# Will this change to a Trainium2 kernel pass its check?

The kernel runs 3 model parts in a row (ditl, santa, persimmon) on the 8 cores of one Trainium2 chip. It is written with Tile and Bass and kept as a source tree under src/, which a build step joins into one file. The check builds it, runs it in the instruction-level simulator with the race detector on, and compares the outputs with a reference. The source before the change passes.

## The change

~~~diff
--- a/src/common/linear.py
+++ b/src/common/linear.py
@@ -33,8 +33,8 @@
             if arrivals:
                 exchange.read(env, arrivals, product)
     return ps
-def add_blocks(env, banks, name, n):
-    ps, recv = banks.next([P, n]), env[name][:].rearrange("p r k t -> p r (k t)")
+def add_blocks(env, banks, name, n, out=None):
+    ps, recv = banks.next([P, n]) if out is None else out, env[name][:].rearrange("p r k t -> p r (k t)")
     for r in range(CORES):
         product = env.nc.tensor.matmul(ps[:], lhsT=env["ident"][:], rhs=recv[:, r, :], start=r == 0, stop=r == CORES - 1)
         exchange.read(env, name, product)
--- a/src/ditl/mlp.py
+++ b/src/ditl/mlp.py
@@ -17,17 +17,29 @@
         yield from line.product(ps, K, pair, g.cols, [w(), h()], [hid(), bias], "scalar", evacuate, f"d_h_{g.name}")
 def down(env, banks, g):
     env.take(f"d_part_{g.name}")
+    part = lambda ks: env[f"d_part_{g.name}"][:, :, ks, :]
     weight, act = lambda k, m: env["d_w_down"][:, k, m * P : (m + 1) * P], lambda k: env[f"d_hid_{g.name}"][:, k, :]
     def evacuate(m, ps):
         copy = env.nc.scalar.copy if m % 2 else env.nc.vector.tensor_copy
         copy(env[f"d_part_{g.name}"][:, :, m, :], ps[:].rearrange("p (r t) -> p r t", r=CORES))
         env.loom.side("act" if m % 2 else "dve", 0.15 + g.cols / 1000)
+        if g.name == "b" and m == K // 2 - 1:
+            exchange.scatter_columns(env, "d_parts_b0", part(slice(0, K // 2)))
     yield from features_by_tokens(env, banks, weight, M, range(K), act, g.cols, evacuate)
-    exchange.scatter_columns(env, f"d_parts_{g.name}", env[f"d_part_{g.name}"][:])
+    if g.name == "b":
+        exchange.scatter_columns(env, "d_parts_b1", part(slice(K // 2, K)))
+    else:
+        exchange.scatter_columns(env, f"d_parts_{g.name}", part(slice(0, K)))
 def finish(env, banks, pool, g):
     n, x, y = g.own, env["d_xf"][:, :, g.mine], env.take(f"d_y_{g.name}")
-    yield PE(CORES * K * n / 1950)
-    ps = add_blocks(env, banks, f"d_parts_{g.name}", K * n)
+    if g.name == "b":
+        ps = banks.next([P, K * n])
+        for half in range(2):
+            yield PE(CORES * K * n / 3900)
+            add_blocks(env, banks, f"d_parts_b{half}", K * n // 2, ps[:, half * K * n // 2 : (half + 1) * K * n // 2])
+    else:
+        yield PE(CORES * K * n / 1950)
+        ps = add_blocks(env, banks, f"d_parts_{g.name}", K * n)
     yield DVE(1.1)
     modulation.add_gated(env, y[:], x, ps[:].rearrange("p (k t) -> p k t", k=K), n, 5)
 def write(env, banks, g, i):
--- a/src/ditl/plan.py
+++ b/src/ditl/plan.py
@@ -48,7 +48,8 @@
     ("d_mixed_b", (48, 8, 128), BF16, "start", "d.out.b", 154080),
     ("d_hid_b", (P, 4, 384), BF16, "d.down.a", "d.fin.a", 191840),
     ("d_part_b", (P, 8, 8, 48), BF16, "d.down.a", "d.down.b", 165536),
-    ("d_parts_b", (P, 8, 8, 48), BF16, "d.out.b", "d.fin.b", 129824),
+    ("d_parts_b0", (P, 8, 4, 48), BF16, "d.out.b", "d.fin.b", 129824),
+    ("d_parts_b1", (P, 8, 4, 48), BF16, "d.out.b", "d.fin.b", 132896),
     ("d_y_b", (P, 8, 48), BF16, "d.fin.b", "s.up.a", 65536),
     ("d_xn_c", (P, 2, 1024), BF16, "start", "start", 43008),
     ("d_xr_b", (P, 8, 48), BF16, "d.out.b", "d.out.b", 51200),
--- a/src/traffic.py
+++ b/src/traffic.py
@@ -1,7 +1,7 @@
 GROUPS = (
     ("d_mod_rows",),
     ("d_mixed_a", "d_mixed_b", "d_mixed_c", "d_h_a", "d_h_b"),
-    ("d_h_c", "d_parts_a", "d_parts_b", "s_h1_a", "s_kv_in_a"),
+    ("d_h_c", "d_parts_a", "d_parts_b0", "d_parts_b1", "s_h1_a", "s_kv_in_a"),
     ("d_parts_c", "s_h1_b", "s_kv_in_b", "s_mixed_a"),
     ("s_mixed_b", "s_h_a"),
     ("s_h_b",),
~~~

## Review

The change splits d_parts_b into d_parts_b0 and d_parts_b1. This search asks which lines of src/ name d_parts or d_part_, and where the two names are placed or counted.

~~~text
$ grep -rnE 'd_part|scatter_columns|add_blocks' src
src/ditl/mlp.py:5:from src.common.linear import add_blocks, features_by_tokens
src/ditl/mlp.py:19:    env.take(f"d_part_{g.name}")
src/ditl/mlp.py:23:        copy(env[f"d_part_{g.name}"][:, :, m, :], ps[:].rearrange("p (r t) -> p r t", r=CORES))
src/ditl/mlp.py:26:    exchange.scatter_columns(env, f"d_parts_{g.name}", env[f"d_part_{g.name}"][:])
src/ditl/mlp.py:30:    ps = add_blocks(env, banks, f"d_parts_{g.name}", K * n)
src/ditl/plan.py:44:    ("d_part_a", (P, 8, 8, 48), BF16, "d.down.a", "d.fin.a", 171680),
src/ditl/plan.py:45:    ("d_parts_a", (P, 8, 8, 48), BF16, "d.out.b", "d.fin.a", 122912),
src/ditl/plan.py:50:    ("d_part_b", (P, 8, 8, 48), BF16, "d.down.a", "d.down.b", 165536),
src/ditl/plan.py:51:    ("d_parts_b", (P, 8, 8, 48), BF16, "d.out.b", "d.fin.b", 129824),
src/ditl/plan.py:62:    ("d_part_c", (P, 8, 8, 32), BF16, "d.fin.a", "d.fin.b", 182176),
src/ditl/plan.py:63:    ("d_parts_c", (P, 8, 8, 32), BF16, "d.fin.a", "d.fin.b", 186272),
src/traffic.py:4:    ("d_h_c", "d_parts_a", "d_parts_b", "s_h1_a", "s_kv_in_a"),
src/traffic.py:5:    ("d_parts_c", "s_h1_b", "s_kv_in_b", "s_mixed_a"),
src/common/linear.py:36:def add_blocks(env, banks, name, n):
src/common/exchange.py:69:def scatter_columns(env, name, send):
src/santa/mlp.py:6:from src.common.linear import accumulating, add_blocks
src/santa/mlp.py:33:            exchange.scatter_columns(env, f"s_parts_{j}a", env[_part(j)][:, :, : K // 2, :])
src/santa/mlp.py:35:        exchange.scatter_columns(env, f"s_parts_{j}b", env[_part(j)][:, :, K // 2 :, :])
src/santa/mlp.py:37:        exchange.scatter_columns(env, f"s_parts_{j}", env[_part(j)][:])
src/santa/mlp.py:51:        ps = add_blocks(env, banks, f"s_parts_{j}{part}", (hi - lo) * OWN)
~~~

The search showed the DiT users in src/ditl/mlp.py, the placements in src/ditl/plan.py, the groups in src/traffic.py and a split scatter already in src/santa/mlp.py. How do read, scatter_columns and their semaphores work in src/common/exchange.py?

~~~text
$ cat -n src/common/exchange.py | sed -n '1,80p'
1	from concourse import mybir
2	from concourse.kernels.custom_comms.operand import DstId, remote_transfer
3	from concourse.libnrt import ArmIdentity
4	from concourse.replica_groups import get_dma_mask_from_physical
5	from src.common.geometry import CORES
6	EVERY_CORE = [list(range(8))]
7	STREAMS = 2
8	ARMS = 128
9	AT = {arm.logical: arm.pa for arm in (ArmIdentity(k, n=ARMS) for k in range(ARMS))}
10	class Traffic:
11	    def __init__(self, env, groups):
12	        self.env, self.groups, self.at, self.open, self.sends = env, groups, -1, {}, {}
13	        self._open_next()
14	    def _open_next(self):
15	        self.at += 1
16	        if self.at == len(self.groups):
17	            return
18	        tiles = {name: self.env.arena.take(name) for name in self.groups[self.at]}
19	        outs, stream = [tile[:] for tile in tiles.values()], self.at % STREAMS
20	        self.guard = self.env.tc.collective(replica_groups=EVERY_CORE, shared_outs=outs, sems=len(tiles), stream=stream)
21	        self.handle = self.guard.__enter__()
22	        self.open = dict(zip(tiles, zip(tiles.values(), self.handle.sems)))
23	    def send(self, name, view, src, sizes, **form):
24	        assert name in self.open, f"{name} is sent, but open are {[*self.open]}"
25	        dst, arrived = self.open.pop(name)
26	        self.env.live[name] = dst
27	        inc = self.handle.remote_dma_broadcast_einops(view(dst) if view else dst[:], src, remote_sem=arrived, sizes=sizes or None, **form)
28	        self.sends[name] = self.handle.last_trigger.ins.name
29	        self.handle.wait_inc(arrived, inc, acquire=[dst[:]])
30	        self.close_if_sent()
31	    def close_if_sent(self):
32	        if not self.open:
33	            self.guard.__exit__(None, None, None)
34	            self._open_next()
35	def _engines(arm):
36	    first = AT[arm.logical - arm.logical % CORES]
37	    return get_dma_mask_from_physical(arm.pa.phys, first.phys), first
38	def to_first(env, name, pieces, store, engine=None):
39	    traffic = env.traffic
40	    assert name in traffic.open, f"{name} is sent, but open are {[*traffic.open]}"
41	    dst, arrived = traffic.open.pop(name)
42	    env.live[name] = dst
43	    total = sum(_engines(ArmIdentity(AT[r].phys, n=ARMS))[0].bit_count() for r in range(CORES))
44	    queue = engine or env.nc.gpsimd
45	    for arm in env.tc.SwitchCoreId([*dict.fromkeys((mybir.EngineType.Pool, queue.engine))], n=ARMS):
46	        (mask, first), rank = _engines(arm), arm.logical % CORES
47	        to = [DstId(rid=first.rid, pnc=first.pnc)]
48	        engines = [1 << b for b in range(16) if mask >> b & 1]
49	        sends = [
50	            remote_transfer(dst_ids=to, dma_engine_mask=sum(engines[i :: len(pieces)]), remote_sem=arrived.sem, src=src, dst=view(dst, rank))
51	            for i, (view, src) in enumerate(pieces)
52	        ]
53	        traffic.handle.remote_dma_fused(sends)
54	        if rank == 0:
55	            traffic.handle.wait_inc(arrived, total, acquire=[dst[:]])
56	            store(queue, dst)
57	    traffic.close_if_sent()
58	def read(env, name, instruction):
59	    why = "the arrivals' semaphore covers this core's own share"
60	    env.tc.declare_no_dep(instruction.ins, env.traffic.sends[name], reason=why)
61	def gather(env, name, src, pattern, view=None, **sizes):
62	    env.traffic.send(name, view, src, sizes, repeat=pattern)
63	def scatter(env, name, src, pattern="R p S f -> S p R f", view=None, **sizes):
64	    env.traffic.send(name, view, src, sizes, rearrange=pattern)
65	def _flat(ap):
66	    return ap.rearrange("p r k t -> p r (k t)")
67	def gather_columns(env, name, own):
68	    gather(env, name, own.rearrange("p k t -> p (k t)"), "R p f -> S p R f", view=lambda tile: _flat(tile[:]))
69	def scatter_columns(env, name, send):
70	    scatter(env, name, _flat(send), view=lambda tile: _flat(tile[:]))
~~~

The search placed d_parts_b at 129824 in src/ditl/plan.py line 51. Which other tiles in that plan lie near bytes 129824 to 135968, and in which stages?

~~~text
$ cat -n src/ditl/plan.py | sed -n '1,80p'
1	from src.common.arena import Region
2	from src.common.env import BF16, F32
3	from src.common.geometry import P
4	TABLE = (
5	    ("d_rows", (P, 128), BF16, "start", "start", 42016),
6	    ("d_cols", (P, 32), F32, "start", "d.out.c", 74560),
7	    ("d_eps", (P, 1), F32, "start", "start", 42816),
8	    ("d_cond", (8, 128), BF16, "start", "start", 42272),
9	    ("d_silu", (P, 8), BF16, "start", "start", 42784),
10	    ("d_mod_rows", (48, 128), F32, "start", "d.mod", 16384),
11	    ("d_b_mod", (6, 128), BF16, "start", "start", 42528),
12	    ("d_mod_own", (6, 128), F32, "start", "start", 41504),
13	    ("d_mod", (P, 8, 6), F32, "d.mod", "d.fin.b", 153888),
14	    ("d_mod_bf", (P, 48), BF16, "d.mod", "d.attn.b", 38912),
15	    ("d_gain", (P, 16), F32, "d.mod", "d.out.c", 74496),
16	    ("d_bias", (P, 8), F32, "d.mod", "d.down.b", 122880),
17	    ("d_pick", (P, 16), BF16, "start", "d.mod", 16896),
18	    ("d_xf", (P, 8, 128), F32, "d.mod", "d.fin.b", 139552),
19	    ("d_h1", (P, 8, 1024), BF16, "start", "d.attn.a", 122912),
20	    ("d_w_mod", (P, 8, 768), BF16, "start", "start", 16928),
21	    ("d_w_qkv", (P, 8, 3, 128), BF16, "start", "d.attn.a", 156128),
22	    ("d_w_o", (P, 8, 1024), BF16, "d.mod", "d.out.c", 163968),
23	    ("d_w_up", (P, 8, 512), BF16, "d.mod", "d.down.b", 65536),
24	    ("d_w_down", (P, 4, 1024), BF16, "d.mod", "d.down.b", 88576),
25	    ("d_q0", (P, 1024), BF16, "start", "d.attn.b", 47104),
26	    ("d_q1", (P, 1024), BF16, "start", "d.attn.b", 49152),
27	    ("d_k0", (P, 1024), BF16, "start", "d.attn.b", 190368),
28	    ("d_k1", (P, 1024), BF16, "start", "d.attn.b", 83968),
29	    ("d_v", (P, 8, 2, 65), BF16, "start", "d.attn.b", 86016),
30	    ("d_x0", (P, 1024), BF16, "start", "d.mod", 0),
31	    ("d_x1", (P, 1024), BF16, "start", "d.mod", 2048),
32	    ("d_x2", (P, 1024), BF16, "start", "d.mod", 4096),
33	    ("d_x3", (P, 1024), BF16, "start", "d.mod", 6144),
34	    ("d_x4", (P, 1024), BF16, "start", "d.mod", 8192),
35	    ("d_x5", (P, 1024), BF16, "start", "d.mod", 10240),
36	    ("d_x6", (P, 1024), BF16, "start", "d.mod", 12288),
37	    ("d_x7", (P, 1024), BF16, "start", "d.mod", 14336),
38	    ("d_xn_a", (P, 3, 1024), BF16, "start", "start", 29216),
39	    ("d_mixed_a", (48, 8, 128), BF16, "start", "d.out.a", 74688),
40	    ("d_xr_a", (P, 8, 48), BF16, "d.out.a", "d.out.b", 138272),
41	    ("d_ht_a", (P, 8, 48), BF16, "d.out.a", "d.out.b", 137504),
42	    ("d_h_a", (P, 8, 8, 48), BF16, "start", "d.out.c", 184224),
43	    ("d_hid_a", (P, 4, 384), BF16, "d.out.b", "d.down.a", 77312),
44	    ("d_part_a", (P, 8, 8, 48), BF16, "d.down.a", "d.fin.a", 171680),
45	    ("d_parts_a", (P, 8, 8, 48), BF16, "d.out.b", "d.fin.a", 122912),
46	    ("d_y_a", (P, 8, 48), BF16, "d.fin.a", "s.up.a", 195168),
47	    ("d_xn_b", (P, 3, 1024), BF16, "start", "start", 35360),
48	    ("d_mixed_b", (48, 8, 128), BF16, "start", "d.out.b", 154080),
49	    ("d_hid_b", (P, 4, 384), BF16, "d.down.a", "d.fin.a", 191840),
50	    ("d_part_b", (P, 8, 8, 48), BF16, "d.down.a", "d.down.b", 165536),
51	    ("d_parts_b", (P, 8, 8, 48), BF16, "d.out.b", "d.fin.b", 129824),
52	    ("d_y_b", (P, 8, 48), BF16, "d.fin.b", "s.up.a", 65536),
53	    ("d_xn_c", (P, 2, 1024), BF16, "start", "start", 43008),
54	    ("d_xr_b", (P, 8, 48), BF16, "d.out.b", "d.out.b", 51200),
55	    ("d_ht_b", (P, 8, 48), BF16, "d.out.b", "d.out.c", 51968),
56	    ("d_h_b", (P, 8, 8, 48), BF16, "start", "d.fin.a", 143648),
57	    ("d_xr_c", (P, 8, 32), BF16, "d.out.b", "d.out.c", 52736),
58	    ("d_ht_c", (P, 8, 32), BF16, "d.out.b", "d.out.c", 53248),
59	    ("d_h_c", (P, 8, 8, 32), BF16, "d.out.b", "d.down.b", 149792),
60	    ("d_mixed_c", (32, 8, 128), BF16, "start", "d.out.c", 182176),
61	    ("d_hid_c", (P, 4, 256), BF16, "d.fin.a", "d.down.b", 96768),
62	    ("d_part_c", (P, 8, 8, 32), BF16, "d.fin.a", "d.fin.b", 182176),
63	    ("d_parts_c", (P, 8, 8, 32), BF16, "d.fin.a", "d.fin.b", 186272),
64	    ("d_y_c", (P, 8, 32), BF16, "d.fin.b", "s.up.b", 104960),
65	    ("d_yrows0", (48, 1024), BF16, "s.up.a", "s.up.b", 102912),
66	    ("d_yrows1", (48, 1024), BF16, "s.up.a", "s.up.a", 44544),
67	    ("d_every0", (P, 3, 1024), BF16, "s.out.b", "s.up.b", 48768),
68	    ("d_every1", (P, 3, 1024), BF16, "s.out.b", "s.up.b", 54912),
69	    ("d_every2", (P, 2, 1024), BF16, "s.out.b", "s.down.5", 32768),
70	    ("d_mrow0", (P, 3, 128), BF16, "start", "d.attn.b", 119296),
71	    ("d_mrow1", (P, 3, 128), BF16, "start", "d.attn.b", 120064),
72	    ("d_v_bias", (P, 128), BF16, "d.mod", "d.attn.a", 73728),
73	    ("d_probe", (1, 1), BF16, "d.down.a", "d.down.a", 204544),
74	    ("d_mt_a", (P, 8, 48), BF16, "d.out.a", "d.out.b", 73728),
75	    ("d_mt_b", (P, 8, 48), BF16, "d.out.b", "d.out.b", 54016),
76	    ("d_mt_c", (P, 8, 32), BF16, "d.out.b", "d.out.c", 54784),
77	    ("d_gated", (P, 8, 48), F32, "d.out.a", "d.fin.b", 135968),
78	    ("d_w0", (P, 8, 384), BF16, "d.mod", "d.attn.b", 39040),
79	    ("d_w1", (P, 8, 384), BF16, "d.mod", "d.attn.b", 57600),
80	    ("d_w2", (P, 8, 384), BF16, "d.mod", "d.attn.b", 32768),
~~~

exchange.py lines 20 to 22 pair each name with one semaphore of its guard and plan.py puts d_parts_b at 129824 for 8*8*48*2 = 6144 bytes, up to 135968 where d_gated begins. 129824 + 8*4*48*2 = 132896 and 132896 + 3072 = 135968, so the halves fill d_parts_b's old bytes. How do features_by_tokens and add_blocks in src/common/linear.py use the banks, the PE yields and the start flags?

~~~text
$ cat -n src/common/linear.py | sed -n '1,70p'
1	from src.common import exchange
2	from src.common.geometry import CORES, P
3	COLUMN = 1 / 1950
4	LEAST = 0.026
5	GRAIN = 0.5
6	def cost(matmuls, columns):
7	    return matmuls * max(LEAST, columns * COLUMN + 0.002)
8	def accumulate(env, ps, pairs):
9	    for _ in accumulating(env, ps, len(pairs), lambda i: pairs[i], 0):
10	        pass
11	def accumulating(env, ps, n, pair, columns, arrivals=None):
12	    traced = 0.0
13	    for i in range(n):
14	        lhsT, rhs = pair(i)
15	        product = env.nc.tensor.matmul(ps, lhsT=lhsT, rhs=rhs, start=i == 0, stop=i == n - 1)
16	        if arrivals:
17	            exchange.read(env, arrivals, product)
18	        traced += cost(1, columns)
19	        if traced >= GRAIN and i < n - 1:
20	            yield traced
21	            traced = 0.0
22	    yield traced
23	def features_by_tokens(env, banks, weight, k_tiles, m_tiles, act, cols, evacuate):
24	    for m in m_tiles:
25	        ps = banks.next([P, cols])
26	        yield from accumulating(env, ps[:], k_tiles, lambda k: (weight(k, m), act(k)), cols)
27	        evacuate(m, ps)
28	def few_tokens(env, banks, weight, k_tiles, m_tiles, act, n, arrivals=None):
29	    ps = banks.next([P, m_tiles, n])
30	    for m in range(m_tiles):
31	        for k in range(k_tiles):
32	            product = env.nc.tensor.matmul(ps[:, m, :], lhsT=weight(k, m), rhs=act(k), start=k == 0, stop=k == k_tiles - 1)
33	            if arrivals:
34	                exchange.read(env, arrivals, product)
35	    return ps
36	def add_blocks(env, banks, name, n):
37	    ps, recv = banks.next([P, n]), env[name][:].rearrange("p r k t -> p r (k t)")
38	    for r in range(CORES):
39	        product = env.nc.tensor.matmul(ps[:], lhsT=env["ident"][:], rhs=recv[:, r, :], start=r == 0, stop=r == CORES - 1)
40	        exchange.read(env, name, product)
41	    return ps
~~~

linear.py line 37 takes one bank per add_blocks, and the change writes two groups into one bank. Open so far: bank reuse during the added yield, start flags in a shared bank. The plan table names stages such as d.down.a, d.down.b, d.fin.a and d.fin.b. Which lines of src/ hold STAGES, the finish tasks and the waits?

~~~text
$ grep -rnE 'd_mlp|finish\(|loom\.until|STAGES|Banks\(|d_fin|\.fin\b|"d\.parts|banks=|ROLES' src
src/ditl/mlp.py:27:def finish(env, banks, pool, g):
src/ditl/plan.py:13:    ("d_mod", (P, 8, 6), F32, "d.mod", "d.fin.b", 153888),
src/ditl/plan.py:18:    ("d_xf", (P, 8, 128), F32, "d.mod", "d.fin.b", 139552),
src/ditl/plan.py:44:    ("d_part_a", (P, 8, 8, 48), BF16, "d.down.a", "d.fin.a", 171680),
src/ditl/plan.py:45:    ("d_parts_a", (P, 8, 8, 48), BF16, "d.out.b", "d.fin.a", 122912),
src/ditl/plan.py:46:    ("d_y_a", (P, 8, 48), BF16, "d.fin.a", "s.up.a", 195168),
src/ditl/plan.py:49:    ("d_hid_b", (P, 4, 384), BF16, "d.down.a", "d.fin.a", 191840),
src/ditl/plan.py:51:    ("d_parts_b", (P, 8, 8, 48), BF16, "d.out.b", "d.fin.b", 129824),
src/ditl/plan.py:52:    ("d_y_b", (P, 8, 48), BF16, "d.fin.b", "s.up.a", 65536),
src/ditl/plan.py:56:    ("d_h_b", (P, 8, 8, 48), BF16, "start", "d.fin.a", 143648),
src/ditl/plan.py:61:    ("d_hid_c", (P, 4, 256), BF16, "d.fin.a", "d.down.b", 96768),
src/ditl/plan.py:62:    ("d_part_c", (P, 8, 8, 32), BF16, "d.fin.a", "d.fin.b", 182176),
src/ditl/plan.py:63:    ("d_parts_c", (P, 8, 8, 32), BF16, "d.fin.a", "d.fin.b", 186272),
src/ditl/plan.py:64:    ("d_y_c", (P, 8, 32), BF16, "d.fin.b", "s.up.b", 104960),
src/ditl/plan.py:77:    ("d_gated", (P, 8, 48), F32, "d.out.a", "d.fin.b", 135968),
src/ditl/run.py:10:from src.ditl import mlp as d_mlp
src/ditl/run.py:71:    p.env.loom.until("d.attn.a" if name == "a" else "d.attn")
src/ditl/run.py:85:        loom.later("d.up.a", d_mlp.up(env, roles["wide"], p.plain, p.d["a"]), after=("d.h.a", 8))
src/ditl/run.py:87:        loom.until("d.out.a")
src/ditl/run.py:89:        loom.until("d.out.b")
src/ditl/run.py:91:        loom.until("d.out.c", "d.up.a")
src/ditl/run.py:99:            loom.later(f"d.up.{name}", d_mlp.up(env, wide, p.plain if name == "b" else p.line, p.d[name]), after=(f"d.h.{name}", 8))
src/ditl/run.py:100:        loom.later(f"d.down.{name}", d_mlp.down(env, wide, p.d[name]), after=(f"d.up.{name}", 0))
src/ditl/run.py:101:    loom.until("d.down.a")
src/main.py:19:        arena = Arena(tc, stack, schedule.regions(), schedule.STAGES)
src/schedule.py:14:STAGES = (
src/schedule.py:15:    "start", "d.mod", "d.attn.a", "d.out.a", "d.attn.b", "d.out.b", "d.attn.c", "d.out.c", "d.down.a", "d.fin.a", "d.down.b",
src/schedule.py:16:    "d.fin.b", "s.attn.a", "s.out.a", "s.attn.b", "s.out.b", "s.up.a", "s.up.b", "s.down.5", "p.qkv", "p.attn", "p.out", "s.down.2", "end",
src/schedule.py:29:    yield "d.fin.a", lambda: santa.enter(p, "a")
src/schedule.py:30:    yield "d.down.b", lambda: loom.until("d.down.c")
src/schedule.py:31:    yield "d.fin.b", lambda: santa.enter(p, "b")
src/schedule.py:40:    yield "p.out", lambda: loom.until(f"s.down.{DOWN_ORDER[-1]}")
src/common/pace.py:6:STAGES = ("shift", "second", "first", "third")
src/common/pace.py:38:        starts = {s: at for s in STAGES if (at := self.ready(s)) is not None}
src/common/consts.py:20:    ("centred_ea", (P, 8, 48), F32, "d.fin.a", "d.down.b", 121344),
src/common/consts.py:21:    ("square_ea", (P, 8, 48), BF16, "d.fin.a", "d.down.b", 129056),
src/common/consts.py:22:    ("centred_eb", (P, 8, 48), F32, "d.fin.b", "d.fin.b", 86272),
src/common/consts.py:23:    ("square_eb", (P, 8, 48), BF16, "d.fin.b", "d.fin.b", 85504),
src/common/consts.py:30:    ("mean_8", (P, P), BF16, "start", "d.fin.b", 139296),
src/santa/mlp.py:38:def finish(env, banks, j):
(80 lines in all)
~~~

schedule.py lines 14 to 31 put d.down.a, d.fin.a, d.down.b and d.fin.b in that order, and lines 29 and 31 call santa.enter. What do schedule.py's regions and steps contain from its first line to its last?

~~~text
$ cat -n src/schedule.py | sed -n '1,50p'
1	from concourse import mybir
2	from src.common import consts
3	from src.common.loom import Loom
4	from src.common.warm import warmer
5	from src.ditl import run as ditl
6	from src.ditl.plan import regions as d_regions
7	from src.persimmon import run as persimmon
8	from src.persimmon.plan import regions as p_regions
9	from src.program import Program
10	from src.santa import run as santa
11	from src.santa.config import DOWN_ORDER
12	from src.santa.plan import regions as s_regions
13	ORDERED = {getattr(mybir.EngineType, name) for name in ("PE", "Activation", "DVE", "Pool", "SP")}
14	STAGES = (
15	    "start", "d.mod", "d.attn.a", "d.out.a", "d.attn.b", "d.out.b", "d.attn.c", "d.out.c", "d.down.a", "d.fin.a", "d.down.b",
16	    "d.fin.b", "s.attn.a", "s.out.a", "s.attn.b", "s.out.b", "s.up.a", "s.up.b", "s.down.5", "p.qkv", "p.attn", "p.out", "s.down.2", "end",
17	)
18	def regions():
19	    return consts.regions() + d_regions() + s_regions() + p_regions()
20	def steps(p):
21	    loom = p.env.loom
22	    yield "start", lambda: ditl.load_first(p)
23	    yield "start", lambda: ditl.first_norm(p)
24	    yield "d.mod", lambda: ditl.modulate(p)
25	    for name in "abc":
26	        yield f"d.attn.{name}", lambda: ditl.attention(p, name)
27	        yield f"d.out.{name}", lambda: ditl.output(p, name)
28	    yield "d.down.a", lambda: ditl.plan_mlp(p)
29	    yield "d.fin.a", lambda: santa.enter(p, "a")
30	    yield "d.down.b", lambda: loom.until("d.down.c")
31	    yield "d.fin.b", lambda: santa.enter(p, "b")
32	    for name in "ab":
33	        yield f"s.attn.{name}", lambda: santa.attention(p, name)
34	        yield f"s.out.{name}", lambda: santa.output(p, name)
35	    for name in "ab":
36	        yield f"s.up.{name}", lambda: santa.up(p, name)
37	    yield "s.down.5", lambda: santa.first_down(p)
38	    yield "p.qkv", lambda: persimmon.rows(p)
39	    yield "p.attn", lambda: persimmon.attention(p)
40	    yield "p.out", lambda: loom.until(f"s.down.{DOWN_ORDER[-1]}")
41	    yield "s.down.2", lambda: santa.last_down(p)
42	def run(env, stack):
43	    program = Program(env, stack)
44	    env.loom = Loom(env.nc, warmer(env, program.roles["warm"]))
45	    with env.tc.manual_schedule(engines=ORDERED):
46	        for stage, step in steps(program):
47	            env.arena.enter(stage)
48	            with env.nc.named_scope(stage):
49	                step()
50	    assert not env.arena.strays, "\n".join(sorted(env.arena.strays))
~~~

schedule.py lines 28 to 31 run plan_mlp, santa.enter a, until d.down.c and santa.enter b, and line 10 imports santa from src/santa/run.py. Where is d_mlp finish called through enter, and which banks do the a, b and c finishes get?

~~~text
$ cat -n src/santa/run.py | sed -n '10,66p'
10	from src.santa import attend as s_attend
11	from src.santa import fold, project
12	from src.santa import load as s_load
13	from src.santa import mlp as s_mlp
14	from src.santa import out as s_out
15	from src.santa.config import DOWN_ORDER
16	def _enter(p, name):
17	    env, pool, s, banks = p.env, p.pool, p.s[name], p.roles["chain" if name == "a" else "spare"]
18	    yield from d_mlp.finish(env, banks, pool, p.d[name])
19	    yield from project.spread(env, banks, pool, s)
20	    yield f"s.h1.{name}"
21	    project.residual(env, p.s_columns, s)
22	    if name == "a":
23	        project.bias_diagonals(env)
24	    yield from project.keys_and_values(env, banks, s)
25	    yield f"s.kv.{name}"
26	def enter(p, name):
27	    env, loom, roles = p.env, p.env.loom, p.roles
28	    if name == "a":
29	        for tile in ("s_k", "s_v", "s_q", "s_xf"):
30	            env.take(tile)
31	        env.nc.gpsimd.memset(env["s_v"][:, :, 128:129], 1.0)
32	        loom.chain("d.fin.a", _enter(p, "a"), after=("d.down.a", 12))
33	        loom.later("s.q.a", project.queries(env, roles["wide"], p.s["a"]), after=("s.h1.a", 8))
34	        loom.until("d.down.b")
35	        return
36	    loom.chain("d.fin.b", _enter(p, "b"), after=("d.down.b", 9))
37	    loom.until("d.fin.a", "s.q.a")
38	    def load_rest(arrived):
39	        env.stream.wait_for(arrived)
40	        s_load.weight(env, "w_up")
41	        p_load.keys(env, range(4))
42	    loom.later("s.attn", s_attend.attend(env, roles, p.pool, p.scratch["s"], load_rest), after=("s.kv.a", 8))
43	    loom.chain("d.fin.c", d_mlp.finish(env, roles["chain"], p.pool, p.d["c"]), after=("d.down.c", 9), eager=False)
44	    loom.until("d.fin.b", "d.fin.c")
45	def attention(p, name):
46	    env, loom, roles = p.env, p.env.loom, p.roles
47	    if name == "a":
48	        p.flips = chain.from_iterable(p_attend.flip_keys(env, roles["work"], c) for c in range(SEQS // CHUNK))
49	        loom.until("s.attn.a", "s.keys")
50	    else:
51	        loom.chain("s.out.b", s_out.chain(env, roles["out_b"], p.pool, p.s_columns, p.s["b"]), after=("s.attn.b", 8))
52	        loom.later("s.up_bias", fold.up_bias(env, roles["two"], p.s_columns), low=True)
53	        loom.until("s.product.b")
54	def output(p, name):
55	    env, loom = p.env, p.env.loom
56	    if name == "a":
57	        loom.chain("s.out.a", s_out.chain(env, p.roles["out_a"], p.pool, p.s_columns, p.s["a"]), after=("s.attn.a", 7))
58	        loom.until("s.attn")
59	        return
60	    loom.until("s.up_bias")
61	    loom.later("s.up.a", s_mlp.up(env, p.roles["wide"], p.plain, p.s["a"]), after=("s.h.a", 8))
62	    loom.until("s.out.a")
63	    env.stream.wait_for(env.live["s_product_b"])
64	    p_load.keys(env, range(4, SEQS // CHUNK))
65	    loom.until("s.out.b")
66	def up(p, name):
~~~

santa/run.py lines 17, 36 and 43 give finish b the role spare and finish c the role chain, with s.attn filling in between at line 42. Where are the roles spare, chain, wide and those of attend used?

~~~text
$ grep -rnE 'roles\b.*=|"spare"|spare=|Banks\(|arena\.bank\(|Roles|roles\[|bank\(' src
src/ditl/run.py:18:    env, work = p.env, p.roles["work"]
src/ditl/run.py:32:    env, work, wide, pool = p.env, p.roles["work"], p.roles["wide"], p.pool
src/ditl/run.py:35:    p.columns_of_x, p.own_x = d_first.columns(env, wide, pool), d_first.own_columns(env, (p.roles["pv"], p.roles["chain"]))
src/ditl/run.py:47:    env, work, wide, pool, columns = p.env, p.roles["work"], p.roles["wide"], p.pool, p.d_columns
src/ditl/run.py:73:    env, loom, roles, columns = p.env, p.env.loom, p.roles, p.d_columns
src/ditl/run.py:76:        modulation.bias_through(env, roles["chain"], env["d_bias"][:, 3:7], lambda k, m: w_up[:, k, m * P : (m + 1) * P], 4, 3, up_bias)()
src/ditl/run.py:78:        work = d_out.chain(env, roles[banks], p.pool, columns, p.d[name], bias)
src/ditl/run.py:83:        p.p_columns.flip(env, roles["spare"])
src/ditl/run.py:84:        loom.later("fold", chain(fold.input_bias(env, roles["spare"], p.s_columns), fold.input_weights(env, p.s_columns)))
src/ditl/run.py:85:        loom.later("d.up.a", d_mlp.up(env, roles["wide"], p.plain, p.d["a"]), after=("d.h.a", 8))
src/ditl/run.py:93:    env, loom, wide, last = p.env, p.env.loom, p.roles["wide"], "d.up.a"
src/ditl/attend.py:54:    shift, units = attention.row_shift(env, roles["s2"]), []
src/ditl/attend.py:58:    q_b = queries_or_keys(env, roles["early"], GROUPS[1], 0, False)
src/ditl/attend.py:59:    fillers = [(("shift", 0), q_b, ()), (("third", 0), values(env, roles["values"]), ())]
src/schedule.py:44:    env.loom = Loom(env.nc, warmer(env, program.roles["warm"]))
src/common/arena.py:49:    def bank(self, first, shape, dtype, name):
src/common/arena.py:57:        return self.arena.bank(first, shape, dtype, self.name)
src/common/attention.py:89:        "first": lambda u: maxima(env, cfg, roles["s1"], pool, u), "shift": lambda u: _shift(env, slots, u),
src/common/attention.py:90:        "third": lambda u: blend(env, cfg, roles["pv"], pool, u.w, u), "second": lambda u: weights(env, cfg, roles["s2"], u.w, u),
src/santa/run.py:17:    env, pool, s, banks = p.env, p.pool, p.s[name], p.roles["chain" if name == "a" else "spare"]
src/santa/run.py:27:    env, loom, roles = p.env, p.env.loom, p.roles
src/santa/run.py:33:        loom.later("s.q.a", project.queries(env, roles["wide"], p.s["a"]), after=("s.h1.a", 8))
src/santa/run.py:42:    loom.later("s.attn", s_attend.attend(env, roles, p.pool, p.scratch["s"], load_rest), after=("s.kv.a", 8))
src/santa/run.py:43:    loom.chain("d.fin.c", d_mlp.finish(env, roles["chain"], p.pool, p.d["c"]), after=("d.down.c", 9), eager=False)
src/santa/run.py:46:    env, loom, roles = p.env, p.env.loom, p.roles
src/santa/run.py:48:        p.flips = chain.from_iterable(p_attend.flip_keys(env, roles["work"], c) for c in range(SEQS // CHUNK))
src/santa/run.py:51:        loom.chain("s.out.b", s_out.chain(env, roles["out_b"], p.pool, p.s_columns, p.s["b"]), after=("s.attn.b", 8))
src/santa/run.py:52:        loom.later("s.up_bias", fold.up_bias(env, roles["two"], p.s_columns), low=True)
src/santa/run.py:57:        loom.chain("s.out.a", s_out.chain(env, p.roles["out_a"], p.pool, p.s_columns, p.s["a"]), after=("s.attn.a", 7))
src/santa/run.py:61:    loom.later("s.up.a", s_mlp.up(env, p.roles["wide"], p.plain, p.s["a"]), after=("s.h.a", 8))
src/santa/run.py:67:    env, loom, banks = p.env, p.env.loom, p.roles["write"]
src/santa/run.py:74:        loom.later("s.up.b", braid(s_mlp.up(env, p.roles["wide"], p.line, p.s["b"]), p.flips, 4))
src/santa/run.py:86:    env, loom, wide, work = p.env, p.env.loom, p.roles["wide"], p.roles["late"]
src/santa/run.py:95:    env, work = p.env, p.roles["late"]
src/santa/run.py:106:    p_out.project_out(p.env, p.roles["late"])
src/santa/attend.py:30:    place_keys(env, roles["s2_s"], a)
src/santa/attend.py:31:    shift = attention.diagonal_shift(env, roles["s2_s"], scratch["diag"])
src/santa/attend.py:33:    fillers = [(("first", HEADS), _later_keys(env, roles["s2_s"], roles["two"], b, then), ("s.kv.b", 7))]
src/santa/attend.py:34:    roles = roles | {"s1": roles["s1_s"], "s2": roles["s2_s"]}
src/persimmon/run.py:7:    env, work = p.env, p.roles["late"]
(43 lines in all)
~~~

Those lines show the uses of roles but not the bank numbers; schedule.py line 9 imports Program from src/program.py, where they are likely set. Which bank numbers does src/program.py give to spare, chain, wide, warm, s1_s, s2_s, pv and two?

~~~text
$ cat -n src/program.py | sed -n '1,70p'
1	from src.common.arena import Banks, Slots
2	from src.common.columns import Columns
3	from src.common.line import Line, Plain
4	from src.ditl.config import COLUMNS as D_COLUMNS
5	from src.ditl.config import GROUPS as D_GROUPS
6	from src.persimmon.config import COLUMNS as P_COLUMNS
7	from src.santa.config import COLUMNS as S_COLUMNS
8	from src.santa.config import DOWN_ORDER
9	from src.santa.config import GROUPS as S_GROUPS
10	class Program:
11	    def __init__(self, env, stack):
12	        self.env, arena = env, env.arena
13	        self.pool = stack.enter_context(env.tc.tile_pool(name="small", bufs=1))
14	        banks = {
15	            "s1": (0, 1, 2), "s2": (3, 4, 5), "work": (4, 5), "pv": (6,), "wide": (0, 1, 2), "chain": (7,),
16	            "late": (4, 6, 7), "warm": (5,), "values": (6, 7), "early": (5,), "write": (6, 7),
17	            "spare": (3,), "four": (4,), "six": (6,), "s1_s": (0, 1), "s2_s": (4, 5), "two": (2,), "out_a": (7, 3), "out_b": (4, 6),
18	        }
19	        self.roles = {name: Banks(arena, firsts, name) for name, firsts in banks.items()}
20	        self.scratch = {
21	            tag: {
22	                "w": Slots(arena, weights), "diag": Slots(arena, (f"{tag}_diag0", f"{tag}_diag1")),
23	                "mrow": Slots(arena, (f"{tag}_mrow0", f"{tag}_mrow1")),
24	            }
25	            for tag, weights in (("d", ("d_w0", "d_w1", "d_w2")), ("s", ("s_w0", "s_w1")))
26	        }
27	        self.d_columns, self.s_columns, self.p_columns = (
28	            Columns(table, f"{tag}_rows", f"{tag}_cols") for table, tag in ((D_COLUMNS, "d"), (S_COLUMNS, "s"), (P_COLUMNS, "p"))
29	        )
30	        self.line, self.plain = Line(env, "line"), Plain(env)
31	        self.d, self.s = {g.name: g for g in D_GROUPS}, {g.name: g for g in S_GROUPS}
32	        self.unfinished, self.writes = list(DOWN_ORDER), [((3, 4, 5), 3, 3), ((0,), 0, 1), ((1,), 1, 1), ((2,), 2, 1)]
~~~

program.py line 17 gives spare bank 3 alone, and line 15 gives chain bank 7. The fold task at src/ditl/run.py line 84 also holds bank 3. How does src/common/loom.py order later tasks and chains across yields?

~~~text
$ cat -n src/common/loom.py | sed -n '18,97p'
18	class Task:
19	    scope: str
20	    work: object
21	    after: tuple
22	    chain: bool
23	    eager: bool = True
24	    ready: float = 0.0
25	    step: object = None
26	class Loom:
27	    def __init__(self, nc, warm):
28	        self.nc, self.warm, self.tasks, self.reached = nc, warm, [], {}
29	        self.t = dict.fromkeys(("pe", "dve", "act", "pool"), 0.0)
30	        self.busy = 0
31	    def later(self, scope, work, after=(), low=False):
32	        self._add(Task(scope, work, after, False), low)
33	    def chain(self, scope, work, after=(), eager=True):
34	        self._add(Task(scope, work, after, True, eager), low=not eager)
35	    def _add(self, task, low=False):
36	        task.ready, task.low = self.t["pe"], low
37	        rank = lambda e: (e.low, not e.chain)
38	        at = sum(rank(e) <= rank(task) for e in self.tasks)
39	        self.tasks.insert(at, task)
40	        if task.chain:
41	            self._resume(task)
42	    def mark(self, name):
43	        self.reached[name] = max(self.reached.get(name, 0.0), self.t["pe"])
44	    def due(self, mark, us):
45	        return mark in self.reached and self.t["pe"] >= self.reached[mark] + us
46	    def spend(self, us):
47	        self.t["pe"] += us
48	    def side(self, engine, us, start=None):
49	        self.t[engine] = max(self.t[engine], (self.t["pe"] if start is None else start) + HOP) + us
50	    def _start(self, task):
51	        mark, us = task.after or (None, 0)
52	        if mark is not None and mark not in self.reached:
53	            return None
54	        ready = max(task.ready, self.reached[mark] + us if mark else 0.0)
55	        return max(self.t[task.step.engine if task.step else "pe"], ready)
56	    def _resume(self, task):
57	        while True:
58	            with self.nc.named_scope(task.scope):
59	                item = next(task.work, None)
60	            if item is None:
61	                self.tasks.remove(task)
62	                self.reached[task.scope] = max(task.ready, self.t["pe"]) if not task.chain else task.ready
63	                return
64	            if isinstance(item, Wait):
65	                task.ready += item.us
66	            elif isinstance(item, str):
67	                self.reached[item] = task.ready if task.chain else self.t["pe"]
68	            elif isinstance(item, (tuple, At)):
69	                if isinstance(item, At):
70	                    task.ready = item.time
71	                else:
72	                    task.after = item
73	                task.step = None
74	                return
75	            else:
76	                break
77	        task.step = item if isinstance(item, Step) else None
78	        if task.step is None:
79	            self.t["pe"] += item
80	            task.ready = self.t["pe"] + (YIELDING if task.chain else 0.0)
81	    def _pick(self, force=False):
82	        best = None
83	        for task in self.tasks:
84	            start = self._start(task)
85	            if start is None:
86	                continue
87	            key = start - (EAGER[task.step.engine] if task.chain and task.eager and task.step else 0.0)
88	            if best is None or key < best[0] - 1e-9:
89	                best = (key, start, task)
90	        if best:
91	            return best[1:]
92	        assert not force or self.tasks
93	        return (self.t["pe"], self.tasks[0]) if force else None
94	    def _advance(self, start, task):
95	        task.after = ()
96	        engine = task.step.engine if task.step else "pe"
97	        idle = start - self.t["pe"]
~~~

loom.py lines 40 to 41 and 56 to 80 resume a chain when it is added, up to its first yield that is neither a Wait nor a string, so banks.next now picks bank 3 at santa/run.py line 36 before d.down.b plus 9, though the first matmul into it comes after the PE yield. Whether a live fold task on bank 3 would clash is open. Where does src/santa/fold.py take banks and yield?

~~~text
$ grep -rnE 'def |banks|yield|later|columns_to_rows' src/santa/fold.py
6:def vectors(env):
8:def _through(env, banks, out, weight, m_tiles, columns, name, biases):
9:    first, ps = columns.at[name][0], banks.next([P, m_tiles])
14:        yield cost(K, 1)
17:    yield 0.0
18:def input_bias(env, banks, columns):
20:    columns.flip(env, banks)
24:    yield from _through(env, banks, lambda: env["s_bias"][:], weight, 4, columns, "santa_b_a", lambda: env["s_cols"][:, first : first + 4])
25:def input_weights(env, columns):
36:        yield At(env.loom.t["pe"] + 0.8)
37:def up_bias(env, banks, columns):
40:    yield from _through(env, banks, lambda: env["s_up_bias"][:], weight, M, columns, "santa_b_m", lambda: columns.of(env, "santa_b_up"))
~~~

fold.py lines 8 to 25 take the spare bank in _through, called by input_bias, before input_weights, whose own lines name no bank. Still open: the copies of m = 4 to 7 write d_part_b while the first scatter reads its columns. Does src/santa/mlp.py send half of its part tile while later copies still fill the other half, and add its blocks half by half?

~~~text
$ cat -n src/santa/mlp.py | sed -n '18,60p'
18	        pair = lambda k: (w()[:, k, m * P : (m + 1) * P], h()[:, :, k, :])
19	        yield from line.product(ps, K, pair, g.cols, [w(), h()], [hid(), bias], "scalar", evacuate, f"s_h_{g.name}")
20	def down(env, banks, j):
21	    g, at = GROUPS[j // 3], (j % 3) * P
22	    env.take(_part(j))
23	    for m in range(0, K, 4):
24	        ps = banks.next([P, 4, P])
25	        for i in range(4):
26	            col = (m + i) * P
27	            pair = lambda k: (env["s_w_down"][:, k, col : col + P], env[f"s_hid_{g.name}"][:, k, at : at + P])
28	            yield from accumulating(env, ps[:, i, :], M, pair, P)
29	        out = env[_part(j)][:, :, m : m + 4, :].rearrange("p r m i -> p m r i")
30	        copy = env.nc.scalar.copy if m % 8 else env.nc.vector.tensor_copy
31	        copy(out, ps[:].rearrange("p m (r i) -> p m r i", r=CORES))
32	        if j == DOWN_ORDER[-1] and m == K // 2 - 4:
33	            exchange.scatter_columns(env, f"s_parts_{j}a", env[_part(j)][:, :, : K // 2, :])
34	    if j == DOWN_ORDER[-1]:
35	        exchange.scatter_columns(env, f"s_parts_{j}b", env[_part(j)][:, :, K // 2 :, :])
36	    else:
37	        exchange.scatter_columns(env, f"s_parts_{j}", env[_part(j)][:])
38	def finish(env, banks, j):
39	    at, parts = slice(OWN * j, OWN * j + OWN), (("", 0, K),)
40	    if j == DOWN_ORDER[-1]:
41	        parts = (("a", 0, K // 2), ("b", K // 2, K))
42	    if j not in (DOWN_ORDER[0], DOWN_ORDER[-1]):
43	        x, y, total = env["s_xf"][:, :, at], env["s_y"][:, :, at], env.take("s_sum")
44	        recv = env[f"s_parts_{j}"][:].rearrange("p r k t -> p (k t) r")
45	        env.nc.vector.tensor_reduce(total[:], recv, axis=mybir.AxisListType.X, op=ALU.add)
46	        env.nc.vector.tensor_add(y, total[:].rearrange("p (k t) -> p k t", k=K), x)
47	        env.loom.side("dve", 2.7)
48	        return
49	    for part, lo, hi in parts:
50	        x, y = env["s_xf"][:, lo:hi, at], env["s_y"][:, lo:hi, at]
51	        ps = add_blocks(env, banks, f"s_parts_{j}{part}", (hi - lo) * OWN)
52	        env.loom.spend(0.06 * (hi - lo))
53	        env.fill(0.3)
54	        env.nc.vector.tensor_add(y, ps[:].rearrange("p (k t) -> p k t", k=hi - lo), x)
55	def write(env, banks, i, first, n):
56	    own, y = n * OWN, env["s_y"][:, :, OWN * first : OWN * (first + n)]
57	    rows, every = env.take(f"s_yrows{i}")[:own, :], f"s_every_{first}"
58	    for half in range(2):
59	        ps = columns_to_rows(env, banks, lambda c: y[:, 8 * half + c, :], own, 8)
60	        env.loom.spend(0.65)
~~~

santa/mlp.py lines 32 to 35 and 49 to 54 do show a half sent mid-loop and blocks added half by half, though into a separate bank tile per half. The wait of later source writers, the start flag's reach and semaphore reuse in the library stay partly open. Does the changed kernel run clean?

## Verdict

1. The change sends group b's down product as two halves, d_parts_b0 after m = 3 and d_parts_b1 after the loop, and adds both into one PSUM tile.
2. Bytes: 129824 + 8*4*48*2 = 132896 and 132896 + 3072 = 135968, so the halves fill the old tile; plan.py line 77 starts d_gated there, consts.py line 21 ends square_ea at 129056 + 768 = 129824.
3. Bank: loom.py line 41 resumes the new chain at once, so banks.next picks bank 3 (program.py line 17) before d.down.b plus 9, while the first matmul into it comes after the PE yield. The fold task of fold.py lines 8 to 25 uses spare too; it is queued earlier, at src/ditl/run.py line 84, and likely finished.
4. Accumulation: the halves use columns 0 to 191 and 192 to 383, one complete group after the other, like linear.py lines 29 to 32. The flag's reach was not read.
5. Semaphores: each half has its own (exchange.py lines 20 to 29), announced after its send. Semaphore reuse in the library is open, likely harmless.
6. Weightiest: copies for m = 4 to 7 write d_part_b while the first scatter reads columns 0 to 3. The columns are disjoint, and the send needs no later copy. santa/mlp.py lines 32 to 35 have the same form. Partly open, likely only delay.

Forecast: passes.

## The check

~~~text
tile_stack_ditl_santa_persimmon.py: 45 modules, 2196 lines
Relative error of output 0 in the simulator: 2.257e-03
Relative error of output 1 in the simulator: 4.508e-03
Relative error of output 2 in the simulator: 5.114e-03
1 passed
~~~

## What the pass rests on

The changed kernel passed, with relative errors of 2.257e-03, 4.508e-03 and 5.114e-03, which does not show why. The early send at mlp.py stands behind the copy of column 3, the last of the four that d_parts_b0 carries. Does the kernel fail if that send stands one column earlier?

The condition m == K // 2 - 1 in src/ditl/mlp.py traces the d_parts_b0 send behind the copy of m = 3, so the trigger follows the writes of all four columns it reads. With m == K // 2 - 2 the send is traced behind m = 2, the copy of m = 3 becomes a later writer, and no write of column 3 of the d_part_b tile is traced ahead of the trigger. Column 3 should then be read before it is written, so a bad read should be reported on the send.

~~~diff
--- a/src/ditl/mlp.py
+++ b/src/ditl/mlp.py
@@ -23,7 +23,7 @@
         copy = env.nc.scalar.copy if m % 2 else env.nc.vector.tensor_copy
         copy(env[f"d_part_{g.name}"][:, :, m, :], ps[:].rearrange("p (r t) -> p r t", r=CORES))
         env.loom.side("act" if m % 2 else "dve", 0.15 + g.cols / 1000)
-        if g.name == "b" and m == K // 2 - 1:
+        if g.name == "b" and m == K // 2 - 2:
             exchange.scatter_columns(env, "d_parts_b0", part(slice(0, K // 2)))
     yield from features_by_tokens(env, banks, weight, M, range(K), act, g.cols, evacuate)
     if g.name == "b":
~~~

The build likely succeeds; the simulator then likely stops at the d_parts_b0 send with a message that d_part_b bytes are uninitialized or belong to another tensor. A wrong output 0 is the less likely outcome.

~~~text
tile_stack_ditl_santa_persimmon.py: 45 modules, 2196 lines
E   concourse.bass_interp.WorkerFailure: Worker process crashed during simulation: 1 (exit code 1), 2 (exit code 1), 4 (exit code 1), 7 (exit code 1), 8 (exit code 1)
E   Worker 1 raised RuntimeError: Attempt to read data for sbuf tensor d_part_b_2122 (id: 173) accessed memory that's potentially conflicting with
E     - d_w_o_501 (debug: Some(OpDebugInfo(OpDebugInfoData { op_name: None, tensorizer_id: None, filename: Some("tile_stack_ditl_santa_persimmon.py"), lineno: Some(51), bass_funcname: Some("common_arena__Arena.take"), kernel_name: Some("test_tile_stack_ditl_santa_persimmon:timed_kernel/d.mod"), 
E    [len(self.mem_ids) = 338]
E   caused by RuntimeError: in instruction I-2147: OpDebugInfo(OpDebugInfoData { op_name: None, tensorizer_id: None, filename: Some("tile_stack_ditl_santa_persimmon.py"), lineno: Some(454), bass_funcname: Some("common_exchange__Traffic.send"), kernel_name: Some("test_tile_stack_ditl_santa_persimmon:timed_kernel/d.fin.a/d.down.b"), 
E   (The other workers' errors are in this exception's `raised`, and on stderr.)
1 failed
~~~

## Why

In src/ditl/mlp.py, the changed down traces the d_parts_b0 send behind the copy of m = 3, the last of the four d_part_b columns it carries, and the d_parts_b1 send behind the loop; this version passed. With the first send one column earlier, worker 1's read of d_part_b in Traffic.send, under d.down.b, met bytes of d_w_o, whose place in src/ditl/plan.py covers that of d_part_b; the message names no column. That failure bears out the first send's place. The runs do not isolate the shared PSUM tile, the sixth semaphore of the third group, or the order of the later copies and the first send. In these runs, d_part sends traced behind the copies of every column they carried held, and one traced ahead of its last column's copy failed.

Read before the verdict: src/common/exchange.py:1-80, src/ditl/plan.py:1-80, src/common/linear.py:1-70, src/schedule.py:1-50, src/santa/run.py:10-66, src/program.py:1-70, src/common/loom.py:18-97, src/santa/mlp.py:18-60.
